# Will this change to a Trainium2 kernel pass its check?

The kernel runs 3 model parts in a row (loftr, wavlm, wan) on the 8 cores of one Trainium2 chip. It is written with Tile and Bass and kept as a source tree under src/, which a build step joins into one file. The check builds it, runs it in the instruction-level simulator with the race detector on, and compares the outputs with a reference. The source before the change passes.

## The change

~~~diff
--- a/src/common/collect.py
+++ b/src/common/collect.py
@@ -1,19 +1,22 @@
 from src.common.arena import Buf
-from src.common.kernel import BF16, P
+from src.common.kernel import BF16, CORES, P
 from src.common.matmul import chunks, transpose
 def plan(name, own, kt, first, last):
-    return [Buf(f"{name}_rowsout", (own, kt * P), BF16, first, last), Buf(f"{name}_all", (own, 8, kt * P), BF16, first, last)]
-def collect(k, name, y, bulk=True):
+    rows = Buf(f"{name}_rowsout", (own, kt * P), BF16, first, last)
+    return [rows, Buf(f"{name}_all", (own, CORES - 1, kt * P), BF16, first, last)]
+def collect(k, name, y, stream="zero"):
     kt, own = y.shape[1], y.shape[2]
-    rows, every = k.tile(f"{name}_rowsout"), k.tile(f"{name}_all")
+    rows, others = k.tile(f"{name}_rowsout"), k.tile(f"{name}_all")
     for a, n in chunks(kt, 8):
         ps = k.banks.tile([own, n * P], BF16, "rows")
         for i in range(n):
             transpose(k, ps[:, i * P : (i + 1) * P], y[:, a + i, :])
         k.nc.scalar.copy(out=rows[:, a * P : (a + n) * P], in_=ps[:])
-    k.exchange.gather(every[:], rows[:], "R p c -> S p R c", bulk)
+    k.exchange.to_zero(others[:], rows[:], stream)
 def store(k, name, out, cuts=None):
-    every = k.tile(f"{name}_all")
-    for rows, mine in cuts or [(slice(0, out.shape[0]), slice(0, every.shape[0]))]:
-        k.nc.sync.dma_start(out=out[rows, :].rearrange("(r c) f -> c r f", r=8), in_=every[mine])
+    mine, others = k.tile(f"{name}_rowsout"), k.tile(f"{name}_all")
+    for rows, own in cuts or [(slice(0, out.shape[0]), slice(0, mine.shape[0]))]:
+        dst = out[rows, :].rearrange("(r c) f -> c r f", r=CORES)
+        k.nc.sync.dma_start(out=dst[:, 0, :], in_=mine[own], cond=k.zero)
+        k.nc.sync.dma_start(out=dst[:, 1:, :], in_=others[own], cond=k.zero)
 
--- a/src/common/exchange.py
+++ b/src/common/exchange.py
@@ -1,5 +1,9 @@
 from contextlib import contextmanager
-from src.common.kernel import EVERY
+from concourse import mybir
+from concourse.libnrt import PhysicalAddress, get_dma_mask_from_physical, logical_to_physical_core_id
+from src.common.kernel import CORES, EVERY
+NODE = 128
+ARMS = 2 * NODE
 def gathering(dst, src, pattern):
     return dst, src, {"repeat": pattern}
 def scattering(dst, src, pattern):
@@ -25,8 +29,23 @@
         with self.round([t[0] for t in transfers], bulk) as r:
             for t in transfers:
                 r.send(t)
+        return r.cc.last_trigger
     def gather(self, dst, src, pattern, bulk=False):
-        self.together(gathering(dst, src, pattern), bulk=bulk)
+        return self.together(gathering(dst, src, pattern), bulk=bulk)
     def scatter(self, dst, src, pattern):
-        self.together(scattering(dst, src, pattern))
+        return self.together(scattering(dst, src, pattern))
+    def to_zero(self, dst, src, stream="zero"):
+        with self.k.tc.collective(replica_groups=EVERY, shared_outs=[dst], sems=1, stream=stream) as cc:
+            for arm in self.k.tc.SwitchCoreId([mybir.EngineType.Pool], n=ARMS):
+                rank = arm.logical % CORES
+                first = arm.logical - rank
+                there, mask = self._route(first, rank, arm.node_id_4)
+                if rank:
+                    cc.remote_dma(dst[:, rank - 1], src, remote_sem=cc.sems[0], pid=there.pnc, routing_id=there.rid, dma_engine_mask=mask)
+                else:
+                    total = sum(self._route(first, r, arm.node_id_4)[1].bit_count() for r in range(1, CORES))
+                    cc.wait_inc(cc.sems[0], total, acquire=[dst])
+    def _route(self, first, rank, node):
+        here, there = (logical_to_physical_core_id(core, node) for core in (first + rank, first))
+        return PhysicalAddress.from_phys(there, node_id=node), get_dma_mask_from_physical(here, there)
 
--- a/src/common/kernel.py
+++ b/src/common/kernel.py
@@ -10,7 +10,7 @@
     def __init__(self, tc, ins, outs):
         self.tc, self.nc, self.ins, self.outs = tc, tc.nc, ins, outs
         self.pid = self.nc.sync.partition_id()
-        self.odd = self.pid % 2
+        self.odd, self.zero = self.pid % 2, self.pid == 0
         self.arena = self.banks = self.spare = self.stream = self.exchange = self.consts = None
     def tile(self, name):
         return self.arena.tile(name)
--- a/src/common/qkv.py
+++ b/src/common/qkv.py
@@ -8,16 +8,14 @@
     _, stationary, kts, t = plain(copy)
     return lambda i, a, n: h[:, a // c : (a + n) // c, i, :], stationary, kts, t
 def feature_tile(k, h, w, col, evacuate):
-    (moving, _, kts, t), first = h, None
+    moving, _, kts, t = h
     for a, n in chunks(t, 512):
         ps = k.banks.tile([P, n], F32, "qk")
         for i in range(kts):
             x = moving(i, a, n)
             out = ps[:] if len(x.shape) == 2 else ps[:].rearrange("p (r c) -> p r c", r=x.shape[1])
-            one = k.nc.tensor.matmul(out, w[:, i, col : col + P], x, start=i == 0, stop=i == kts - 1)
-            first = first or one
+            k.nc.tensor.matmul(out, w[:, i, col : col + P], x, start=i == 0, stop=i == kts - 1)
         evacuate(a, ps)
-    return first
 def values(k, h, w, col, d, bias, out):
     _, stationary, kts, t = h
     wide = d + d // 2
--- a/src/common/tokenmlp.py
+++ b/src/common/tokenmlp.py
@@ -1,17 +1,15 @@
 from src.common.fmnorm import down
 from src.common.kernel import ACT, ALU, F32, P
 def project(k, pairs_of, n_tiles, t, done):
-    per, first = 512 // t, None
+    per = 512 // t
     for a in range(0, n_tiles, per):
         m = min(per, n_tiles - a)
         ps = k.banks.tile([P, m, t], F32, "proj")
         for i in range(m):
             pairs = list(pairs_of(a + i))
             for j, (lhsT, rhs) in enumerate(pairs):
-                one = k.nc.tensor.matmul(ps[:, i, :], lhsT, rhs, start=j == 0, stop=j == len(pairs) - 1)
-                first = first or one
+                k.nc.tensor.matmul(ps[:, i, :], lhsT, rhs, start=j == 0, stop=j == len(pairs) - 1)
         done(a, ps)
-    return first
 def cols(w, kt, n):
     return w[:, kt, n * P : (n + 1) * P]
 def gelu_into(k, pre, hid, bias):
--- a/src/loftr/attention.py
+++ b/src/loftr/attention.py
@@ -38,5 +38,5 @@
     send, got = k.tile("l_send"), k.tile("l_got")
     k.nc.vector.tensor_copy(out=send[:, :, 0:HEAD], in_=ps[:, 0:512].rearrange("p (s c) -> p s c", c=HEAD))
     k.nc.vector.tensor_copy(out=send[:, :, HEAD:], in_=ps[:, 512:T].rearrange("p (s c) -> p s c", c=TAIL))
-    k.exchange.scatter(got[:], send[:], "R p S c -> S p R c")
+    return k.exchange.scatter(got[:], send[:], "R p S c -> S p R c")
 
--- a/src/loftr/plan.py
+++ b/src/loftr/plan.py
@@ -9,10 +9,10 @@
     b = [
         *(Buf(f"l_in{i}", (P, KT * P), BF16, "first", "l.norm") for i in range(TILES)),
         Buf("l_n", (P, TILES, KT * P), BF16, "l.norm", "l.norm"),
-        Buf("l_own", (OWN, KT * P), BF16, "first", "l.norm"),
+        Buf("l_own", (OWN, KT * P), BF16, "start", "l.norm"),
         Buf("l_hT", (P, KT, T), BF16, "l.norm", "l.qkv"),
         Buf("l_res", (P, KT, OWN), F32, "l.norm", "l.proj"),
-        Buf("l_wqkv", (P, KT, 2 * D + 2 * D + WIDE), BF16, "first", "l.qkv"),
+        Buf("l_wqkv", (P, KT, 2 * D + 2 * D + WIDE), BF16, "start", "l.qkv"),
         Buf("l_bv", (1, WIDE), BF16, "first", "l.qkv"),
         Buf("l_low", (P, T), F32, "l.qkv", "l.qkv"),
         Buf("l_exp", (P, T), F32, "l.qkv", "l.qkv"),
--- a/src/loftr/tail.py
+++ b/src/loftr/tail.py
@@ -10,9 +10,8 @@
     def done(a, ps):
         span = slice(a, a + ps.shape[1])
         k.nc.vector.tensor_tensor(out=x1[:, span, :], in0=ps[:], in1=k.tile("l_res")[:, span, :], op=ALU.add)
-    first = tokenmlp.project(k, pairs, KT, OWN, done)
+    tokenmlp.project(k, pairs, KT, OWN, done)
     fmnorm.layernorm(k, "l_ln2", x1[:], k.tile("l_h2")[:], EPS, cols["g_m"], cols["b_m"])
-    return first
 def mlp(k, cols):
     h, wup, wdn, hid = k.tile("l_h2"), k.tile("l_wup"), k.tile("l_wdn"), k.tile("l_hid")
     x1, y, every = k.tile("l_x1"), k.tile("l_y"), k.tile("l_yall")
@@ -28,7 +27,7 @@
             k.nc.vector.tensor_tensor(out=out, in0=ps[:, :, cut], in1=x1[:, span, cut], op=ALU.add)
     tokenmlp.project(k, lambda n: ((tokenmlp.cols(wdn, i, n), hid[:, i, :]) for i in range(HIDDEN // P)), KT, OWN, done)
 def hand_over(k):
-    k.exchange.gather(k.tile("w_xT")[:], k.tile("l_y")[:], "R p k c -> S p R k c")
+    return k.exchange.gather(k.tile("w_xT")[:], k.tile("l_y")[:], "R p k c -> S p R k c")
 def output(k):
     every = k.tile("l_yall")
     k.nc.gpsimd.tensor_copy(out=every[:, :, 0:HEAD], in_=k.tile("l_y")[:])
--- a/src/main.py
+++ b/src/main.py
@@ -10,7 +10,7 @@
         spec |= {f"wan_w_{c}": (None, PAIR), f"wan_b_{c}": (PAIR,)}
     for c in ("g_qn", "g_kn", "g_ckn"):
         spec[f"wan_{c}"] = (PAIR,)
-    spec |= {"wan_w_mod": (None, ALL), "wan_b_mod": (ALL,), "wan_w_up": (None, ALL), "wan_b_up": (ALL,)}
+    spec |= {"wan_w_up": (None, ALL), "wan_b_up": (ALL,)}
     spec |= {"wan_w_down": (ALL, None), "wan_mem": ("hbm", None)}
     spec["wavlm_pos_bias"] = (PAIR, None)
     return spec
--- a/src/schedule.py
+++ b/src/schedule.py
@@ -39,74 +39,84 @@
     k.stream.at("first")
     k.l_cols = cols = l_plan.columns(k)
     headsplit.value_row(k, "l_bv", k.ins["loftr_b_v"], l_plan.D)
-    k.w_cols, k.n_cols = w_plan.columns(k), n_plan.columns(k)
-    headsplit.value_row(k, "w_bv", k.ins["wavlm_b_v"], w_plan.D)
-    headsplit.value_row(k, "n_bv", k.ins["wan_b_v"], n_plan.D)
-    k.stream.small("n_bcv", [(k.tile("n_bcv")[:], k.ins["wan_b_cv"].rearrange("(o n) -> o n", o=1))])
     k.stream.at("start")
     stage(k)
     l_norm.run(k, cols.turn())
     stage(k)
     l_attention.project(k, cols)
     stage(k)
-    l_attention.run(k)
+    gate = l_attention.run(k)
     stage(k)
-    warm(k, 12)
-    k.stream.at("l.proj", l_tail.project(k, cols))
+    warm(k, 16)
+    k.stream.at("l.proj", gate)
+    k.w_cols, k.n_cols = w_plan.columns(k), n_plan.columns(k)
+    headsplit.value_row(k, "w_bv", k.ins["wavlm_b_v"], w_plan.D)
+    headsplit.value_row(k, "n_bv", k.ins["wan_b_v"], n_plan.D)
+    k.stream.small("n_bcv", [(k.tile("n_bcv")[:], k.ins["wan_b_cv"].rearrange("(o n) -> o n", o=1))])
+    l_tail.project(k, cols)
     stage(k)
     l_tail.mlp(k, cols)
-    l_tail.hand_over(k)
+    k.gate = l_tail.hand_over(k)
 def wavlm(k):
+    stage(k)
     cols = k.w_cols.turn()
     k.n_cols.turn()
-    l_tail.output(k)
     w_tail.residual(k, cols)
     n_modulation.silu(k, k.n_cols)
     stage(k)
+    warm(k, 20)
+    k.stream.at("w.qkv", k.gate)
+    w_attention.project(k, cols)
+    stage(k)
+    l_tail.output(k)
+    gate = w_attention.run(k)
+    stage(k)
+    k.stream.at("w.proj", gate)
+    n_modulation.make(k, k.n_cols, 0)
     warm(k, 12)
-    k.stream.at("w.qkv", w_attention.project(k, cols))
-    stage(k)
-    w_attention.run(k)
-    stage(k)
-    l_tail.store_output(k)
-    n_modulation.make(k, k.n_cols)
-    stage(k)
-    warm(k, 4)
-    k.stream.at("w.proj", w_tail.project(k, cols))
+    w_tail.project(k, cols)
     stage(k)
     w_tail.mlp(k, cols)
     stage(k)
-    n_modulation.derive(k, k.n_cols)
+    n_modulation.derive_first(k)
+    l_tail.store_output(k)
     n_weights.effective(k)
-    n_tail.first_norm(k)
-    stage(k)
-    n_weights.biases(k, k.n_cols)
+    k.gate = n_tail.first_norm(k)
 def wan(k):
     cols = k.n_cols
     stage(k)
-    w_tail.output(k)
+    n_weights.biases(k, cols)
+    warm(k, 16)
     stage(k)
-    k.stream.at("n.qkv", n_attention.project(k))
+    k.stream.at("n.qkv", k.gate)
+    gate = n_attention.project(k)
     n_rope.tables(k)
     stage(k)
+    k.stream.at("n.rope", gate)
     n_memory.make(k, cols)
     stage(k)
-    k.stream.at("n.rope", n_attention.normalize(k))
+    n_attention.normalize(k)
     n_memory.share(k)
     stage(k)
-    n_attention.run(k)
+    w_tail.output(k)
+    n_modulation.make(k, cols, 1)
+    gate = n_attention.run(k)
+    stage(k)
+    k.stream.at("n.proj", gate)
+    n_modulation.derive_others(k, cols)
+    n_tail.residual(k)
+    n_memory.scale(k)
+    warm(k, 16)
+    n_tail.project(k)
     stage(k)
     w_tail.store_output(k)
-    n_memory.scale(k)
-    stage(k)
-    warm(k, 8)
-    k.stream.at("n.proj", n_tail.project(k))
     n_tail.queries(k, cols)
     stage(k)
     n_cross.run(k)
     stage(k)
     n_tail.output(k, cols)
     stage(k)
+    warm(k, 8)
     n_mlp.up(k, cols)
     stage(k)
     n_mlp.down_parts(k)
--- a/src/wan/attention.py
+++ b/src/wan/attention.py
@@ -7,29 +7,27 @@
 def project(k):
     h, w = qkv.gathered(k, k.tile("n_nT"), k.tile("n_nP")), k.tile("n_weff")
     bias, gain, sums = k.tile("n_bias"), k.tile("n_gain"), k.tile("n_sums")
-    firsts = []
     for i in range(4):
         one = slice(i, i + 1)
         def evacuate(a, ps):
             k.nc.scalar.activation(out=k.tile(f"n_sq{i}")[:], in_=ps[:], func=ACT.Square, bias=bias[:, one])
             k.nc.vector.tensor_scalar(out=k.tile(f"n_raw{i}")[:], in0=ps[:], scalar1=bias[:, one], scalar2=gain[:, one], op0=ALU.add, op1=ALU.mult)
-        firsts.append(qkv.feature_tile(k, h, w, i * P, evacuate))
+        qkv.feature_tile(k, h, w, i * P, evacuate)
     for i in (0, 1):
         ps = k.banks.tile([1, T], F32, "sums")
         k.nc.tensor.matmul(ps[:], k.consts.ones[:, 0:1], k.tile(f"n_sq{2 * i}")[:], start=True, stop=False)
         k.nc.tensor.matmul(ps[:], k.consts.half, k.tile(f"n_sq{2 * i + 1}")[:], start=False, stop=True)
         k.nc.vector.tensor_copy(out=sums[:, i, :], in_=ps[:])
-    k.exchange.gather(k.tile("n_sumall")[:], sums[:], "R p i c -> S (R p) i c")
+    trigger = k.exchange.gather(k.tile("n_sumall")[:], sums[:], "R p i c -> S (R p) i c")
     qkv.values(k, h, w, 4 * D, D, k.tile("n_bveff")[:], k.tile("n_v"))
-    return firsts[0]
+    return trigger
 def normalize(k):
-    every, root, firsts = k.tile("n_sumall"), k.tile("n_root"), []
+    every, root = k.tile("n_sumall"), k.tile("n_root")
     for i in (0, 1):
         ps = k.banks.tile([P, T], F32, "root")
-        firsts.append(k.nc.tensor.matmul(ps[:], k.consts.ones8, every[:, i, :], start=True, stop=True))
+        k.nc.tensor.matmul(ps[:], k.consts.ones8, every[:, i, :], start=True, stop=True)
         inv_root(k, root[:, i, :], ps[:], F, EPS)
     rope.turn(k, root)
-    return firsts[0]
 def run(k):
     probs = (k.tile("n_p0"), k.tile("n_p1"))
     for slot in (0, 1):
@@ -47,5 +45,5 @@
     for name, cols in (("A", slice(0, D)), ("B", slice(D, WIDE))):
         send = k.tile(f"n_send{name}")
         k.nc.scalar.copy(out=send[:], in_=attend.turned(k, out, cols, "turn")[:])
-    k.exchange.together(*(scattering(k.tile(f"n_got{s}")[:], k.tile(f"n_send{s}")[:], "R p (S c) -> S p R c") for s in "AB"))
+    return k.exchange.together(*(scattering(k.tile(f"n_got{s}")[:], k.tile(f"n_send{s}")[:], "R p (S c) -> S p R c") for s in "AB"))
 
--- a/src/wan/config.py
+++ b/src/wan/config.py
@@ -3,7 +3,7 @@
 KT, HALF, TILES, WIDE = F // P, F // P // 2, T // P, D + D // 2
 EPS, SCALE = 1e-6, 0.088388348
 OWN = T // CORES
-MODS = 6 * KT // CORES
+MODS = 2 * KT // CORES, 4 * KT // CORES
 UP = HIDDEN // CORES
 UP_TILES = [(a, min(P, UP - a)) for a in range(0, UP, P)]
 GROUP = 3
--- a/src/wan/mlp.py
+++ b/src/wan/mlp.py
@@ -36,6 +36,6 @@
             k.nc.tensor.matmul(ps[:], k.consts.eye, got[:, j, r], start=r == 0, stop=r == 7)
         k.nc.vector.tensor_tensor(out=t[:, span, :], in0=ps[:], in1=down(gate[:, span], OWN), op=ALU.mult)
         k.nc.vector.tensor_tensor(out=y[:, span, :], in0=t[:, span, :], in1=x2[:, span, :], op=ALU.add)
-    collect(k, "n", y[:], bulk=False)
+    collect(k, "n", y[:])
     store(k, "n", k.outs[2])
 
--- a/src/wan/modulation.py
+++ b/src/wan/modulation.py
@@ -2,24 +2,26 @@
 from src.wan.config import GATE1, GATE2, KT, MODS, SCALE1, SCALE2, SHIFT1
 def silu(k, cols):
     k.nc.scalar.activation(out=k.tile("n_silu")[:], in_=cols["cond"], func=ACT.Silu)
-def make(k, cols):
-    w, s, own = k.tile("n_wmod"), k.tile("n_silu"), k.tile("n_modown")
-    ps = k.spare.tile([P, MODS], F32, "mod")
-    for c in range(MODS):
+def make(k, cols, group):
+    w, s, own = k.tile(f"n_wmod{group}"), k.tile("n_silu"), k.tile(f"n_modown{group}")
+    n = MODS[group]
+    ps = k.spare.tile([P, n], F32, "mod")
+    for c in range(n):
         for i in range(KT):
             k.nc.tensor.matmul(ps[:, c : c + 1], w[:, i, c * P : (c + 1) * P], s[:, i : i + 1], start=i == 0, stop=i == KT - 1)
-    k.nc.vector.tensor_tensor(out=own[:], in0=ps[:], in1=cols["b_mod"], op=ALU.add)
-    k.exchange.gather(k.tile("n_mod")[:], own[:], "R p c -> S p R c")
+    k.nc.vector.tensor_tensor(out=own[:], in0=ps[:], in1=cols[f"b_mod{group}"], op=ALU.add)
+    k.exchange.gather(k.tile(f"n_mod{group}")[:], own[:], "R p c -> S p R c", bulk=True)
 def mod(k, which):
-    return k.tile("n_mod")[:].rearrange("p r c -> p (r c)")[:, which * KT : (which + 1) * KT]
+    group, at = (0, which) if which < 2 else (1, which - 2)
+    return k.tile(f"n_mod{group}")[:].rearrange("p r c -> p (r c)")[:, at * KT : (at + 1) * KT]
 GAIN1, GAIN2, BIAS1, BIAS2 = range(4)
 def derived(k, which):
-    return k.tile("n_modx")[:, which, :]
-def derive(k, cols):
-    v = k.nc.vector
-    for which, src in ((GAIN1, SCALE1), (GAIN2, SCALE2)):
-        v.tensor_scalar(out=derived(k, which), in0=mod(k, src), scalar1=1.0, scalar2=None, op0=ALU.add)
+    return k.tile(f"n_modx{which}")[:]
+def derive_first(k):
+    k.nc.vector.tensor_scalar(out=derived(k, GAIN1), in0=mod(k, SCALE1), scalar1=1.0, scalar2=None, op0=ALU.add)
+    k.nc.vector.tensor_copy(out=k.tile("n_shift")[:], in_=mod(k, SHIFT1))
+def derive_others(k, cols):
+    k.nc.vector.tensor_scalar(out=derived(k, GAIN2), in0=mod(k, SCALE2), scalar1=1.0, scalar2=None, op0=ALU.add)
     for which, gate, bias in ((BIAS1, GATE1, "b_o"), (BIAS2, GATE2, "b_down")):
-        v.tensor_tensor(out=derived(k, which), in0=mod(k, gate), in1=cols[bias], op=ALU.mult)
-    v.tensor_copy(out=k.tile("n_shift")[:], in_=mod(k, SHIFT1))
+        k.nc.vector.tensor_tensor(out=derived(k, which), in0=mod(k, gate), in1=cols[bias], op=ALU.mult)
 
--- a/src/wan/plan.py
+++ b/src/wan/plan.py
@@ -1,3 +1,4 @@
+from concourse import bass
 from src.common import attend, collect, fmnorm, headsplit, softmax, vectors
 from src.common.arena import Buf
 from src.common.kernel import BF16, F32, P
@@ -7,16 +8,19 @@
 QKV = 4 * D + WIDE
 def early():
     return [
-        Buf("n_wmod", (P, KT, MODS * P), BF16, "l.proj", "w.proj"),
-        Buf("n_silu", (P, KT), BF16, "w.qkv", "w.proj"),
-        Buf("n_modown", (P, MODS), F32, "w.proj", "w.proj"),
-        Buf("n_mod", (P, 8, MODS), F32, "w.proj", "n.out"),
-        Buf("n_modx", (P, 4, KT), F32, "w.proj", "n.out"),
+        Buf("n_wmod0", (P, KT, MODS[0] * P), BF16, "w.qkv", "w.proj"),
+        Buf("n_wmod1", (P, KT, MODS[1] * P), BF16, "n.rope", "n.attn"),
+        Buf("n_silu", (P, KT), BF16, "w.qkv", "n.attn"),
+        Buf("n_modown0", (P, MODS[0]), F32, "w.proj", "w.mlp"),
+        Buf("n_modown1", (P, MODS[1]), F32, "n.attn", "n.proj"),
+        Buf("n_mod0", (P, 8, MODS[0]), F32, "w.proj", "n.qkv"),
+        Buf("n_mod1", (P, 8, MODS[1]), F32, "n.attn", "n.out"),
+        *(Buf(f"n_modx{i}", (P, KT), F32, "n.attn" if i else "w.proj", "n.out") for i in range(4)),
         Buf("n_shift", (P, KT), BF16, "w.proj", "n.qkv"),
         Buf("n_mem", (P, KT * P), BF16, "w.proj", "n.rope"),
         Buf("n_memT", (P, KT, P), BF16, "n.rope", "n.rope"),
         Buf("n_wck", (P, KT, GROUP * D), BF16, "w.proj", "n.rope"),
-        Buf("n_wcv", (P, KT, GROUP * D), BF16, "w.proj", "n.rope"),
+        Buf("n_wcv", (P, KT, GROUP * D), BF16, "n.qkv", "n.rope"),
         Buf("n_bcv", (1, GROUP * D), BF16, "first", "n.rope"),
         Buf("n_bv", (1, WIDE), BF16, "first", "n.qkv"),
         Buf("n_bveff", (1, WIDE), BF16, "w.mlp", "n.qkv"),
@@ -63,11 +67,11 @@
 def tail():
     pairs = HEADS // 2
     return [
-        Buf("n_woA", (D, 8, F), BF16, "n.qkv", "n.proj"),
+        Buf("n_woA", (D, 8, F), BF16, "n.rope", "n.proj"),
         Buf("n_woB", (D // 2, 8, F), BF16, "n.rope", "n.proj"),
         Buf("n_wcq", (P, KT, F), BF16, "n.rope", "n.proj"),
         Buf("n_wco", (P, KT, F), BF16, "n.proj", "n.co"),
-        Buf("n_res", (P, KT, OWN), F32, "n.qkv", "n.proj"),
+        Buf("n_res", (P, KT, OWN), F32, "n.attn", "n.proj"),
         Buf("n_x1", (P, KT, OWN), F32, "n.proj", "n.co"),
         Buf("n_x1b", (P, KT, OWN), BF16, "n.proj", "n.proj"),
         Buf("n_cqraw", (P, KT, OWN), F32, "n.proj", "n.cross"),
@@ -92,6 +96,11 @@
     ] + fmnorm.plan("n_ln1", HALF, OWN, "w.mlp") + fmnorm.plan("n_ln2", KT, OWN, "n.co") + collect.plan("n", OWN, KT, "n.out", "n.out")
 def buffers():
     return early() + attention() + tail() + vectors.plan("n", 104, "first", "w.qkv", "n.out")
+def mod_slice(k, group):
+    n = MODS[group] * P
+    return bass.ds(k.pid * n + (2 * F if group else 0), n)
+def mod_columns(k, tile, group):
+    return [(tile[:], k.ins["wan_w_mod"][:, mod_slice(k, group)].rearrange("(kt p) c -> p kt c", p=P))]
 def loads():
     def rows(name):
         return lambda k, t: [(t[:], k.ins[name].rearrange("(kt p) c -> p kt c", p=P))]
@@ -100,7 +109,7 @@
     def down_rows(k, t):
         return [(t[0:n, i, :], k.ins["wan_w_down"][a : a + n, :]) for i, (a, n) in enumerate(UP_TILES)]
     return [
-        Load("n_wmod", rows("wan_w_mod")),
+        Load("n_wmod0", lambda k, t: mod_columns(k, t, 0)),
         Load("n_wraw", lambda k, t: headsplit.weight_pieces(k, t, D, *(k.ins[f"wan_w_{c}"] for c in "qkv"))),
         Load("n_trig", trig),
         Load("n_mem", lambda k, t: [(t[:], k.ins["wan_mem"][:, :])]),
@@ -108,6 +117,7 @@
         Load("n_wcv", rows("wan_w_cv")),
         Load("n_woA", lambda k, t: headsplit.head_rows(t[:], k.ins["wan_w_o"], D)),
         Load("n_woB", lambda k, t: headsplit.half_rows(t[:], k.ins["wan_w_o"], D)),
+        Load("n_wmod1", lambda k, t: mod_columns(k, t, 1)),
         Load("n_wcq", rows("wan_w_cq")),
         Load("n_wco", rows("wan_w_co")),
         Load("n_wup", rows("wan_w_up")),
@@ -116,7 +126,8 @@
 def columns(k):
     i = k.ins
     parts = [("cond", whole(i["wan_cond"].rearrange("o f -> (o f)")))]
-    parts += [(c, whole(i[f"wan_{c}"])) for c in ("b_mod", "b_o", "b_cq", "g_cqn", "b_co", "b_down", "b_up", "b_ck", "g_ckn")]
+    parts += [(c, whole(i[f"wan_{c}"])) for c in ("b_o", "b_cq", "g_cqn", "b_co", "b_down", "b_up", "b_ck", "g_ckn")]
+    parts += [(f"b_mod{g}", [(0, MODS[g] * P, i["wan_b_mod"][mod_slice(k, g)])]) for g in (0, 1)]
     parts += [(c, headsplit.columns(k, i[f"wan_{c}"], D, "q")) for c in ("b_q", "b_k", "g_qn", "g_kn")]
     return vectors.Columns(k, "n", parts)
 
--- a/src/wan/tail.py
+++ b/src/wan/tail.py
@@ -5,9 +5,11 @@
 from src.wan.config import EPS, F, GATE1, HALF, KT, OWN, SCALE, SENDS, SHIFT2
 from src.wan.modulation import BIAS1, GAIN2, derived, mod
 def first_norm(k):
+    y = k.tile("w_y")
+    fmnorm.layernorm(k, "n_ln1", y[:], k.tile("n_n")[:], EPS, xb=y[:])
+    return k.exchange.gather(k.tile("n_nT")[:], k.tile("n_n")[:], "R p k c -> S p R k c")
+def residual(k):
     y, res = k.tile("w_y"), k.tile("n_res")
-    fmnorm.layernorm(k, "n_ln1", y[:], k.tile("n_n")[:], EPS, xb=y[:])
-    k.exchange.gather(k.tile("n_nT")[:], k.tile("n_n")[:], "R p k c -> S p R k c")
     for half in (0, 1):
         span = slice(half * HALF, (half + 1) * HALF)
         k.nc.gpsimd.tensor_tensor(out=res[:, span, :], in0=y[:], in1=down(derived(k, BIAS1)[:, span], OWN), op=ALU.add)
@@ -22,7 +24,7 @@
         k.nc.vector.tensor_tensor(out=x1[:, span, :], in0=ps[:], in1=down(gate[:, span], OWN), op=ALU.mult)
         k.nc.vector.tensor_tensor(out=x1[:, span, :], in0=x1[:, span, :], in1=res[:, span, :], op=ALU.add)
         k.nc.scalar.copy(out=k.tile("n_x1b")[:, span, :], in_=x1[:, span, :])
-    return tokenmlp.project(k, pairs, KT, OWN, done)
+    tokenmlp.project(k, pairs, KT, OWN, done)
 def queries(k, cols):
     x, w, raw, sq, r, q = (k.tile(n) for n in ("n_x1b", "n_wcq", "n_cqraw", "n_cqsq", "n_cqr", "n_cq"))
     def done(a, ps):
@@ -42,5 +44,5 @@
     tokenmlp.project(k, lambda n: [(tokenmlp.cols(w, i, n), mix[:, i, :]) for i in range(KT)], KT, OWN, done)
     fmnorm.layernorm(k, "n_ln2", x2[:], k.tile("n_h")[:], EPS, derived(k, GAIN2), mod(k, SHIFT2))
     per, every, own = KT // SENDS, k.tile("n_hT"), k.tile("n_h")
-    k.exchange.together(*(gathering(every[:, i], own[:, i * per : (i + 1) * per, :], "R p k c -> S p R k c") for i in range(SENDS)))
+    return k.exchange.together(*(gathering(every[:, i], own[:, i * per : (i + 1) * per, :], "R p k c -> S p R k c") for i in range(SENDS)))
 
--- a/src/wavlm/attention.py
+++ b/src/wavlm/attention.py
@@ -7,10 +7,9 @@
         k.nc.vector.tensor_scalar(out=k.tile("w_q")[:], in0=ps[:], scalar1=cols["b_q"], scalar2=SCALE, op0=ALU.add, op1=ALU.mult)
     def k_out(a, ps):
         k.nc.vector.tensor_scalar(out=k.tile("w_k")[:], in0=ps[:], scalar1=cols["b_k"], scalar2=None, op0=ALU.add)
-    first = qkv.feature_tile(k, h, w, 0, q_out)
+    qkv.feature_tile(k, h, w, 0, q_out)
     qkv.feature_tile(k, h, w, 2 * D, k_out)
     qkv.values(k, h, w, 4 * D, D, k.tile("w_bv")[:], k.tile("w_v"))
-    return first
 def run(k):
     q, kk, bias = k.tile("w_q"), k.tile("w_k"), k.tile("w_hankel")
     flip, probs = k.consts.flip, (k.tile("w_p0"), k.tile("w_p1"))
@@ -38,5 +37,5 @@
     ps = attend.turned(k, out, slice(0, WIDE), "turn")
     send, got = k.tile("w_send"), k.tile("w_got")
     k.nc.vector.tensor_copy(out=send[:], in_=ps[:])
-    k.exchange.scatter(got[:], send[:], "R p (S c) -> S p R c")
+    return k.exchange.scatter(got[:], send[:], "R p (S c) -> S p R c")
 
--- a/src/wavlm/plan.py
+++ b/src/wavlm/plan.py
@@ -31,9 +31,9 @@
         Buf("w_y", (P, KT, OWN), BF16, "w.mlp", "n.proj"),
     ]
     for i in range(UP_PARTS):
-        b.append(Buf(f"w_wup{i}", (P, KT, HIDDEN // UP_PARTS), BF16, "w.qkv", "w.mlp"))
+        b.append(Buf(f"w_wup{i}", (P, KT, HIDDEN // UP_PARTS), BF16, ("l.proj", "l.proj", "w.qkv")[i], "w.mlp"))
     for i in range(DOWN_PARTS):
-        b.append(Buf(f"w_wdn{i}", (P, HIDDEN // P, KT * P // DOWN_PARTS), BF16, "w.proj", "w.mlp"))
+        b.append(Buf(f"w_wdn{i}", (P, HIDDEN // P, KT * P // DOWN_PARTS), BF16, ("w.qkv", "w.proj", "w.proj")[i], "w.mlp"))
     b += attend.plan("w", TILES, D, "w.attn") + softmax.plan("w", TILES, "w.attn") + fmnorm.plan("w_ln1", KT, OWN, "w.proj")
     b += fmnorm.plan("w_ln2", KT, OWN, "w.mlp") + collect.plan("w", OWN, KT, "n.qkv", "n.proj")
     return b + vectors.plan("w", 72, "first", "w.qkv", "w.mlp")
--- a/src/wavlm/tail.py
+++ b/src/wavlm/tail.py
@@ -14,9 +14,8 @@
 def project(k, cols):
     got, wo, x1 = k.tile("w_got"), k.tile("w_wo"), k.tile("w_x1")
     pairs = lambda n: ((wo[:, r, n * P : (n + 1) * P], got[:, r, :]) for r in range(8))
-    first = tokenmlp.project(k, pairs, KT, OWN, added(k, x1, k.tile("w_res")))
+    tokenmlp.project(k, pairs, KT, OWN, added(k, x1, k.tile("w_res")))
     fmnorm.layernorm(k, "w_ln1", x1[:], k.tile("w_h")[:], EPS, cols["g_a"], cols["b_a"], wide=k.tile("w_x2")[:])
-    return first
 def mlp(k, cols):
     h, hid, x2, x3 = k.tile("w_h"), k.tile("w_hid"), k.tile("w_x2"), k.tile("w_x3")
     k.nc.vector.tensor_tensor(out=x2[:], in0=x2[:], in1=down(cols["b_down"], OWN), op=ALU.add)
~~~

## Review

The diff rewrites the order of phases in src/schedule.py, moves warm, stage and stream.at, and gates stream.at by what the exchanges return instead of by a first matmul. In which order does src/schedule.py call stage, warm and stream.at around the changed hunk?

~~~text
$ cat -n src/schedule.py | sed -n '1,80p'
1	from contextlib import ExitStack
2	from src.common import consts, headsplit
3	from src.common.arena import Arena, Banks
4	from src.common.exchange import Exchange
5	from src.common.kernel import Kernel
6	from src.common.order import stage, warm
7	from src.common.stream import Stream
8	from src.loftr import attention as l_attention
9	from src.loftr import norm as l_norm
10	from src.loftr import plan as l_plan
11	from src.loftr import tail as l_tail
12	from src.wan import attention as n_attention
13	from src.wan import cross as n_cross
14	from src.wan import memory as n_memory
15	from src.wan import mlp as n_mlp
16	from src.wan import modulation as n_modulation
17	from src.wan import plan as n_plan
18	from src.wan import rope as n_rope
19	from src.wan import tail as n_tail
20	from src.wan import weights as n_weights
21	from src.wavlm import attention as w_attention
22	from src.wavlm import plan as w_plan
23	from src.wavlm import tail as w_tail
24	STAGES = ["first", "start", "l.norm", "l.qkv", "l.attn", "l.proj", "l.mlp", "w.qkv", "w.attn", "w.proj", "w.mlp"]
25	STAGES += ["n.qkv", "n.rope", "n.attn", "n.proj", "n.cross", "n.co", "n.up", "n.down", "n.out"]
26	def run(tc, ins, outs):
27	    with ExitStack() as stack:
28	        k = Kernel(tc, ins, outs)
29	        bufs = consts.plan("first", "n.out") + l_plan.buffers() + w_plan.buffers() + n_plan.buffers()
30	        k.arena = Arena(k, bufs, STAGES, stack)
31	        k.banks, k.spare = Banks(k.arena, range(0, 6), "m"), Banks(k.arena, (6, 7), "s")
32	        k.stream, k.exchange = Stream(k, l_plan.loads() + w_plan.loads() + n_plan.loads()), Exchange(k)
33	        k.nc.scalar.preload_act_table_set("natural_log_exp_and_others")
34	        k.consts = consts.Consts(k)
35	        loftr(k)
36	        wavlm(k)
37	        wan(k)
38	def loftr(k):
39	    k.stream.at("first")
40	    k.l_cols = cols = l_plan.columns(k)
41	    headsplit.value_row(k, "l_bv", k.ins["loftr_b_v"], l_plan.D)
42	    k.w_cols, k.n_cols = w_plan.columns(k), n_plan.columns(k)
43	    headsplit.value_row(k, "w_bv", k.ins["wavlm_b_v"], w_plan.D)
44	    headsplit.value_row(k, "n_bv", k.ins["wan_b_v"], n_plan.D)
45	    k.stream.small("n_bcv", [(k.tile("n_bcv")[:], k.ins["wan_b_cv"].rearrange("(o n) -> o n", o=1))])
46	    k.stream.at("start")
47	    stage(k)
48	    l_norm.run(k, cols.turn())
49	    stage(k)
50	    l_attention.project(k, cols)
51	    stage(k)
52	    l_attention.run(k)
53	    stage(k)
54	    warm(k, 12)
55	    k.stream.at("l.proj", l_tail.project(k, cols))
56	    stage(k)
57	    l_tail.mlp(k, cols)
58	    l_tail.hand_over(k)
59	def wavlm(k):
60	    cols = k.w_cols.turn()
61	    k.n_cols.turn()
62	    l_tail.output(k)
63	    w_tail.residual(k, cols)
64	    n_modulation.silu(k, k.n_cols)
65	    stage(k)
66	    warm(k, 12)
67	    k.stream.at("w.qkv", w_attention.project(k, cols))
68	    stage(k)
69	    w_attention.run(k)
70	    stage(k)
71	    l_tail.store_output(k)
72	    n_modulation.make(k, k.n_cols)
73	    stage(k)
74	    warm(k, 4)
75	    k.stream.at("w.proj", w_tail.project(k, cols))
76	    stage(k)
77	    w_tail.mlp(k, cols)
78	    stage(k)
79	    n_modulation.derive(k, k.n_cols)
80	    n_weights.effective(k)
~~~

schedule.py lines 24 to 25 give the stage names, and line 30 hands them with every Buf to Arena; stage, warm and Stream come from order.py and stream.py. Their bodies were not shown. From the Buf names in the diff: what does src/common/arena.py contain?

~~~text
$ grep -rnE '.*' src/common/arena.py
1:from dataclasses import dataclass
2:from concourse import bass, mybir
3:from src.common.kernel import BF16, F32
4:BANKS, BANK_BYTES = 8, 2048
5:SBUF_BYTES = 204 * 1024
6:SIZES = {F32: 4, BF16: 2, mybir.dt.int32: 4}
7:@dataclass
8:class Buf:
9:    name: str
10:    shape: tuple
11:    dtype: object
12:    born: str
13:    dies: str
14:    offset: int = -1
15:    @property
16:    def bytes(self):
17:        n = SIZES[self.dtype]
18:        for d in self.shape[1:]:
19:            n *= d
20:        return (n + 31) // 32 * 32
21:def first_fit(bufs, at):
22:    done = []
23:    for b in bufs:
24:        rivals = [d for d in done if at[d.born] <= at[b.dies] and at[b.born] <= at[d.dies]]
25:        spots = [0] + sorted(d.offset + d.bytes for d in rivals)
26:        b.offset = next(s for s in spots if all(s + b.bytes <= d.offset or d.offset + d.bytes <= s for d in rivals))
27:        done.append(b)
28:    return max(b.offset + b.bytes for b in done)
29:def place(bufs, stages):
30:    at = {s: i for i, s in enumerate(stages)}
31:    assert all(at[b.born] <= at[b.dies] for b in bufs), [b for b in bufs if at[b.born] > at[b.dies]]
32:    area = lambda b: b.bytes * (at[b.dies] - at[b.born] + 1)
33:    keys = [lambda b: -b.bytes, lambda b: -area(b), lambda b: (-(b.bytes // 8192), at[b.born]), lambda b: (-(b.bytes // 8192), -at[b.dies])]
34:    orders = [sorted(bufs, key=key) for key in keys]
35:    best = min(range(len(orders)), key=lambda i: first_fit(orders[i], at))
36:    peak = first_fit(orders[best], at)
37:    assert peak <= SBUF_BYTES, f"the plan needs {peak} bytes"
38:    return peak
39:class Arena:
40:    def __init__(self, k, bufs, stages, stack):
(59 lines in all)
~~~

Line 7 of schedule.py and the stream.at hunks of the diff name Stream: which queue carries a load, what does the gate of stream.at order, and when is a tile taken?

~~~text
$ cat -n src/common/stream.py | sed -n '1,70p'
1	from dataclasses import dataclass
2	from concourse import mybir
3	DEPTH = 5
4	@dataclass
5	class Load:
6	    name: str
7	    pieces: object
8	class Stream:
9	    def __init__(self, k, loads):
10	        self.k, self.loads, self.count = k, loads, 0
11	        self.ring = [k.tc.alloc_semaphore(f"stream{i}") for i in range(DEPTH)]
12	    def at(self, stage, gate=None):
13	        for load in self.loads:
14	            if self.k.arena.bufs[load.name].born == stage:
15	                self.issue(load, gate)
16	                gate = None
17	    def small(self, name, pieces):
18	        self.section(name, self.k.tile(name), pieces, self.k.tc.alloc_semaphore(name))
19	    def issue(self, load, gate=None):
20	        tile = self.k.tile(load.name)
21	        self.section(load.name, tile, list(load.pieces(self.k, tile)), self.ring[self.count % DEPTH], gate)
22	        self.count += 1
23	    def section(self, name, tile, pieces, sem, gate=None):
24	        with self.k.tc.tile_critical(name=f"load_{name}", done={(sem, 16 * len(pieces)): [tile[:]]}) as section:
25	            if gate is not None:
26	                info = mybir.DependencyInfo(mybir.DependencyClass.Sync, mybir.DependencyReason.DATA)
27	                self.k.tc.add_manual_dep(section, gate.ins.name, info, reason="queue policy")
28	            for dst, src in pieces:
29	                self.k.nc.sync.dma_start(out=dst, in_=src).then_inc(sem, 16)
~~~

The grep gave arena.py lines 1 to 40: tiles may share bytes when their stage intervals do not overlap. stream.py line 21 reuses DEPTH 5 semaphores for the loads that issue takes, and line 24 promises 16 per piece. Open hazards: a use outside its interval, and reuse of a ring semaphore. How does Arena hand out tiles?

~~~text
$ cat -n src/common/arena.py | sed -n '39,59p'
39	class Arena:
40	    def __init__(self, k, bufs, stages, stack):
41	        names = [b.name for b in bufs]
42	        assert len(set(names)) == len(names), [n for n in names if names.count(n) > 1]
43	        self.peak = place(bufs, stages)
44	        self.bufs, self.tiles = {b.name: b for b in bufs}, {}
45	        self.pool = stack.enter_context(k.tc.tile_pool(name="arena", bufs=1))
46	        self.psum = stack.enter_context(k.tc.tile_pool(name="banks", bufs=1, space=bass.MemoryType.PSUM))
47	    def tile(self, name):
48	        if name not in self.tiles:
49	            b = self.bufs[name]
50	            self.tiles[name] = self.pool.tile(list(b.shape), b.dtype, name=name, tag=name, offset=b.offset)
51	        return self.tiles[name]
52	class Banks:
53	    def __init__(self, arena, banks, label):
54	        self.arena, self.banks, self.label, self.n = arena, list(banks), label, 0
55	    def tile(self, shape, dtype=F32, what="ps"):
56	        bank = self.banks[self.n % len(self.banks)]
57	        self.n += 1
58	        name = f"{self.label}_{what}_{self.n}"
59	        return self.arena.psum.tile(list(shape), dtype, name=name, tag=name, offset=bank * BANK_BYTES)
~~~

The diff adds mod_slice, a column slice whose offset depends on k.pid, and changes the loads. src/wan/plan.py holds the wan tiles of the diff: which intervals does it list near the changed hunks?

~~~text
$ cat -n src/wan/plan.py | sed -n '1,80p'
1	from src.common import attend, collect, fmnorm, headsplit, softmax, vectors
2	from src.common.arena import Buf
3	from src.common.kernel import BF16, F32, P
4	from src.common.stream import Load
5	from src.common.vectors import whole
6	from src.wan.config import D, F, GROUP, HALF, HEADS, KT, MEM, MODS, OWN, SENDS, T, TILES, UP, UP_TILES, WIDE
7	QKV = 4 * D + WIDE
8	def early():
9	    return [
10	        Buf("n_wmod", (P, KT, MODS * P), BF16, "l.proj", "w.proj"),
11	        Buf("n_silu", (P, KT), BF16, "w.qkv", "w.proj"),
12	        Buf("n_modown", (P, MODS), F32, "w.proj", "w.proj"),
13	        Buf("n_mod", (P, 8, MODS), F32, "w.proj", "n.out"),
14	        Buf("n_modx", (P, 4, KT), F32, "w.proj", "n.out"),
15	        Buf("n_shift", (P, KT), BF16, "w.proj", "n.qkv"),
16	        Buf("n_mem", (P, KT * P), BF16, "w.proj", "n.rope"),
17	        Buf("n_memT", (P, KT, P), BF16, "n.rope", "n.rope"),
18	        Buf("n_wck", (P, KT, GROUP * D), BF16, "w.proj", "n.rope"),
19	        Buf("n_wcv", (P, KT, GROUP * D), BF16, "w.proj", "n.rope"),
20	        Buf("n_bcv", (1, GROUP * D), BF16, "first", "n.rope"),
21	        Buf("n_bv", (1, WIDE), BF16, "first", "n.qkv"),
22	        Buf("n_bveff", (1, WIDE), BF16, "w.mlp", "n.qkv"),
23	        Buf("n_ckraw", (P, GROUP, P), F32, "n.rope", "n.rope"),
24	        Buf("n_cksq", (P, GROUP, P), BF16, "n.rope", "n.rope"),
25	        Buf("n_ckown", (P, GROUP, P), BF16, "n.rope", "n.attn"),
26	        Buf("n_cvown", (P, GROUP * D), BF16, "n.rope", "n.attn"),
27	        Buf("n_cksum", (1, P), F32, "n.rope", "n.attn"),
28	        Buf("n_ckall", (8, P), F32, "n.rope", "n.proj"),
29	        Buf("n_ckr", (P, 2, P), F32, "n.proj", "n.proj"),
30	        Buf("n_ck", (P, 8, GROUP, P), BF16, "n.rope", "n.cross"),
31	        Buf("n_cv", (P, 8, GROUP * D), BF16, "n.rope", "n.cross"),
32	        Buf("n_trig", (P, 2, TILES, D // 2), BF16, "w.proj", "n.qkv"),
33	        Buf("n_trig2", (P, 2, TILES, D // 2, 2), BF16, "n.qkv", "n.qkv"),
34	        Buf("n_cos", (P, T), BF16, "n.qkv", "n.rope"),
35	        Buf("n_sin", (P, T), BF16, "n.qkv", "n.rope"),
36	        Buf("n_wraw", (P, KT, QKV), BF16, "w.proj", "n.qkv"),
37	        Buf("n_wtmp", (P, QKV), F32, "w.mlp", "n.qkv"),
38	        Buf("n_weff", (P, HALF, QKV), BF16, "w.mlp", "n.qkv"),
39	        Buf("n_bias", (P, 4), F32, "w.mlp", "n.qkv"),
40	        Buf("n_gain", (P, 4), F32, "w.mlp", "n.qkv"),
41	    ]
42	def attention():
43	    b = [
44	        Buf("n_n", (P, HALF, OWN), BF16, "w.mlp", "n.qkv"),
45	        Buf("n_nT", (P, 8, HALF, OWN), BF16, "w.mlp", "n.qkv"),
46	        Buf("n_nP", (P, HALF, T), BF16, "n.qkv", "n.qkv"),
47	        Buf("n_v", (P, TILES, WIDE + 2), BF16, "n.qkv", "n.attn"),
48	        Buf("n_sums", (1, 2, T), F32, "n.qkv", "n.rope"),
49	        Buf("n_sumall", (8, 2, T), F32, "n.qkv", "n.rope"),
50	        Buf("n_root", (P, 2, T), F32, "n.rope", "n.rope"),
51	        Buf("n_sendA", (D, T), BF16, "n.attn", "n.proj"),
52	        Buf("n_sendB", (D // 2, T), BF16, "n.attn", "n.proj"),
53	        Buf("n_gotA", (D, 8, OWN), BF16, "n.attn", "n.proj"),
54	        Buf("n_gotB", (D // 2, 8, OWN), BF16, "n.attn", "n.proj"),
55	        Buf("n_p0", (P, TILES, T), BF16, "n.attn", "n.attn"),
56	        Buf("n_p1", (P, TILES, T), BF16, "n.attn", "n.attn"),
57	    ]
58	    for i in range(4):
59	        b += [Buf(f"n_sq{i}", (P, T), BF16, "n.qkv", "n.qkv"), Buf(f"n_raw{i}", (P, T), BF16, "n.qkv", "n.rope")]
60	        b += [Buf(f"n_c{i}", (P, T), BF16, "n.rope", "n.rope"), Buf(f"n_s{i}", (P, T), BF16, "n.rope", "n.rope")]
61	        b += [Buf(f"n_qk{i}", (P, T), BF16, "n.rope", "n.attn")]
62	    return b + attend.plan("n", TILES, D, "n.attn") + softmax.plan("n", TILES, "n.attn")
63	def tail():
64	    pairs = HEADS // 2
65	    return [
66	        Buf("n_woA", (D, 8, F), BF16, "n.qkv", "n.proj"),
67	        Buf("n_woB", (D // 2, 8, F), BF16, "n.rope", "n.proj"),
68	        Buf("n_wcq", (P, KT, F), BF16, "n.rope", "n.proj"),
69	        Buf("n_wco", (P, KT, F), BF16, "n.proj", "n.co"),
70	        Buf("n_res", (P, KT, OWN), F32, "n.qkv", "n.proj"),
71	        Buf("n_x1", (P, KT, OWN), F32, "n.proj", "n.co"),
72	        Buf("n_x1b", (P, KT, OWN), BF16, "n.proj", "n.proj"),
73	        Buf("n_cqraw", (P, KT, OWN), F32, "n.proj", "n.cross"),
74	        Buf("n_cqsq", (P, KT, OWN), BF16, "n.proj", "n.cross"),
75	        Buf("n_cqr", (P, OWN), F32, "n.proj", "n.cross"),
76	        Buf("n_cq", (P, KT, OWN), BF16, "n.proj", "n.cross"),
77	        Buf("n_cmax", (P, pairs), F32, "n.cross", "n.cross"),
78	        Buf("n_csum", (P, pairs), F32, "n.cross", "n.cross"),
79	        Buf("n_cp", (P, pairs, MEM), BF16, "n.cross", "n.cross"),
80	        Buf("n_cpT", (P, pairs, 2, P), BF16, "n.cross", "n.cross"),
~~~

arena.py line 50 gives each tile a fixed offset once. The plan lines confirm n_silu, n_mod and n_woA as the diff states. l_tail.output moves from before w.qkv into w.attn, and l_tail.store_output moves behind w_tail.mlp. Until which stage do l_y, l_yall and the collect tiles of loftr live?

~~~text
$ cat -n src/loftr/plan.py | sed -n '8,67p'
8	def buffers():
9	    b = [
10	        *(Buf(f"l_in{i}", (P, KT * P), BF16, "first", "l.norm") for i in range(TILES)),
11	        Buf("l_n", (P, TILES, KT * P), BF16, "l.norm", "l.norm"),
12	        Buf("l_own", (OWN, KT * P), BF16, "first", "l.norm"),
13	        Buf("l_hT", (P, KT, T), BF16, "l.norm", "l.qkv"),
14	        Buf("l_res", (P, KT, OWN), F32, "l.norm", "l.proj"),
15	        Buf("l_wqkv", (P, KT, 2 * D + 2 * D + WIDE), BF16, "first", "l.qkv"),
16	        Buf("l_bv", (1, WIDE), BF16, "first", "l.qkv"),
17	        Buf("l_low", (P, T), F32, "l.qkv", "l.qkv"),
18	        Buf("l_exp", (P, T), F32, "l.qkv", "l.qkv"),
19	        Buf("l_bq1", (P, 2), F32, "l.qkv", "l.qkv"),
20	        Buf("l_q", (P, T), BF16, "l.qkv", "l.attn"),
21	        Buf("l_k", (P, T), BF16, "l.qkv", "l.attn"),
22	        Buf("l_v", (P, TILES, WIDE + 2), BF16, "l.qkv", "l.attn"),
23	        Buf("l_p0", (P, TILES, T), BF16, "l.attn", "l.attn"),
24	        Buf("l_p1", (P, TILES, T), BF16, "l.attn", "l.attn"),
25	        Buf("l_send", (WIDE, 8, OWN), BF16, "l.attn", "l.attn"),
26	        Buf("l_got", (WIDE, 8, OWN), BF16, "l.attn", "l.proj"),
27	        Buf("l_wo", (WIDE, 8, KT * P), BF16, "start", "l.proj"),
28	        Buf("l_x1", (P, KT, OWN), F32, "l.proj", "l.mlp"),
29	        Buf("l_h2", (P, KT, OWN), BF16, "l.proj", "l.mlp"),
30	        Buf("l_wup", (P, KT, HIDDEN), BF16, "start", "l.mlp"),
31	        Buf("l_wdn", (P, HIDDEN // P, KT * P), BF16, "start", "l.mlp"),
32	        Buf("l_pre", (P, HIDDEN // P, OWN), F32, "l.mlp", "l.mlp"),
33	        Buf("l_hid", (P, HIDDEN // P, OWN), BF16, "l.mlp", "l.mlp"),
34	        Buf("l_y", (P, KT, HEAD), BF16, "l.mlp", "w.proj"),
35	        Buf("l_yall", (P, KT, OWN), BF16, "l.mlp", "w.qkv"),
36	    ]
37	    b += tokennorm.plan("l_ln", TILES, "l.norm") + attend.plan("l", TILES, D, "l.attn") + fmnorm.plan("l_ln2", KT, OWN, "l.proj")
38	    b += collect.plan("l", OWN, KT, "l.mlp", "w.proj")
39	    return b + vectors.plan("l", 64, "first", "l.norm", "l.mlp")
40	def x_rows(i):
41	    return lambda k, t: [(t[:], k.ins["loftr_x"][i * P : (i + 1) * P, :])]
42	def loads():
43	    def rows(name):
44	        return lambda k, t: [(t[:], k.ins[name].rearrange("(kt p) c -> p kt c", p=P))]
45	    return [
46	        *(Load(f"l_in{i}", x_rows(i)) for i in range(TILES)),
47	        Load("l_wqkv", lambda k, t: headsplit.weight_pieces(k, t, D, *(k.ins[f"loftr_w_{c}"] for c in "qkv"))),
48	        Load("l_own", own_rows),
49	        Load("l_wo", lambda k, t: headsplit.head_rows(t[0:D], k.ins["loftr_w_o"], D) + headsplit.half_rows(t[D:WIDE], k.ins["loftr_w_o"], D)),
50	        Load("l_wup", rows("loftr_w_mup")),
51	        Load("l_wdn", rows("loftr_w_mdown")),
52	    ]
53	def columns(k):
54	    i = k.ins
55	    parts = [(c, whole(i[f"loftr_{c}"])) for c in ("g_a", "b_a", "b_o", "g_m", "b_m", "b_mup", "b_mdown")]
56	    parts += [(c, headsplit.columns(k, i[f"loftr_{c}"], D, "q")) for c in ("b_q", "b_k")]
57	    return vectors.Columns(k, "l", parts)
~~~

The diff also moves w_tail.output into n.attn and changes births of w_wup and w_wdn. Until which stage do w_y, w_x3 and the tiles that w_tail.output reads live, and what order do the wavlm loads have?

~~~text
$ cat -n src/wavlm/plan.py | sed -n '6,65p'
6	from src.common.vectors import whole
7	from src.wavlm.config import BIAS_MID, BLOCK, D, HIDDEN, KT, OWN, T, TILES, WIDE
8	UP_PARTS, DOWN_PARTS = 3, 3
9	def buffers():
10	    b = [
11	        Buf("w_xT", (P, 8, KT, OWN), BF16, "l.mlp", "w.qkv"),
12	        Buf("w_xP", (P, KT, T), BF16, "w.qkv", "w.qkv"),
13	        Buf("w_wqkv", (P, KT, 4 * D + WIDE), BF16, "l.proj", "w.qkv"),
14	        Buf("w_bv", (1, WIDE), BF16, "first", "w.qkv"),
15	        Buf("w_hankel", (P, 2, 3 * P), BF16, "l.proj", "w.attn"),
16	        Buf("w_q", (P, T), BF16, "w.qkv", "w.attn"),
17	        Buf("w_k", (P, T), BF16, "w.qkv", "w.attn"),
18	        Buf("w_v", (P, TILES, WIDE + 2), BF16, "w.qkv", "w.attn"),
19	        Buf("w_p0", (P, TILES, BLOCK), BF16, "w.attn", "w.attn"),
20	        Buf("w_p1", (P, TILES, BLOCK), BF16, "w.attn", "w.attn"),
21	        Buf("w_send", (WIDE, T), BF16, "w.attn", "w.attn"),
22	        Buf("w_got", (WIDE, 8, OWN), BF16, "w.attn", "w.proj"),
23	        Buf("w_wo", (WIDE, 8, KT * P), BF16, "l.proj", "w.proj"),
24	        Buf("w_res", (P, KT, OWN), F32, "w.qkv", "w.proj"),
25	        Buf("w_x1", (P, KT, OWN), F32, "w.proj", "w.proj"),
26	        Buf("w_x2", (P, KT, OWN), F32, "w.proj", "w.mlp"),
27	        Buf("w_h", (P, KT, OWN), BF16, "w.proj", "w.mlp"),
28	        Buf("w_pre", (P, HIDDEN // P, OWN), F32, "w.mlp", "w.mlp"),
29	        Buf("w_hid", (P, HIDDEN // P, OWN), BF16, "w.mlp", "w.mlp"),
30	        Buf("w_x3", (P, KT, OWN), F32, "w.mlp", "w.mlp"),
31	        Buf("w_y", (P, KT, OWN), BF16, "w.mlp", "n.proj"),
32	    ]
33	    for i in range(UP_PARTS):
34	        b.append(Buf(f"w_wup{i}", (P, KT, HIDDEN // UP_PARTS), BF16, "w.qkv", "w.mlp"))
35	    for i in range(DOWN_PARTS):
36	        b.append(Buf(f"w_wdn{i}", (P, HIDDEN // P, KT * P // DOWN_PARTS), BF16, "w.proj", "w.mlp"))
37	    b += attend.plan("w", TILES, D, "w.attn") + softmax.plan("w", TILES, "w.attn") + fmnorm.plan("w_ln1", KT, OWN, "w.proj")
38	    b += fmnorm.plan("w_ln2", KT, OWN, "w.mlp") + collect.plan("w", OWN, KT, "n.qkv", "n.proj")
39	    return b + vectors.plan("w", 72, "first", "w.qkv", "w.mlp")
40	def hankel(k, tile):
41	    src = k.ins["wavlm_pos_bias"]
42	    first = BIAS_MID - (2 * P - 1)
43	    out = []
44	    for slot, head in ((0, k.odd * 2), (1, 1)):
45	        row = src[bass.ds(head, 1), first : first + 1]
46	        out.append((tile[:, slot, :], bass.AP(row.tensor, row.offset, [[1, P], [1, 3 * P]])))
47	    return out
48	def block(name, i, parts):
49	    def pieces(k, tile):
50	        src = k.ins[name].rearrange("(kt p) c -> p kt c", p=P)
51	        n = src.shape[2] // parts
52	        return [(tile[:], src[:, :, i * n : (i + 1) * n])]
53	    return pieces
54	def loads():
55	    out = [
56	        Load("w_wqkv", lambda k, t: headsplit.weight_pieces(k, t, D, *(k.ins[f"wavlm_w_{c}"] for c in "qkv"))),
57	        Load("w_hankel", hankel),
58	        Load("w_wo", lambda k, t: headsplit.head_rows(t[0:D], k.ins["wavlm_w_o"], D) + headsplit.half_rows(t[D:WIDE], k.ins["wavlm_w_o"], D)),
59	    ]
60	    out += [Load(f"w_wup{i}", block("wavlm_w_up", i, UP_PARTS)) for i in range(UP_PARTS)]
61	    return out + [Load(f"w_wdn{i}", block("wavlm_w_down", i, DOWN_PARTS)) for i in range(DOWN_PARTS)]
62	def columns(k):
63	    i = k.ins
64	    parts = [(c, whole(i[f"wavlm_{c}"])) for c in ("b_o", "g_a", "b_a", "b_up", "b_down", "g_m", "b_m")]
65	    parts += [(c, headsplit.columns(k, i[f"wavlm_{c}"], D, "q")) for c in ("b_q", "b_k")]
~~~

The diff calls collective with sems=1 and stream="zero", remote_dma and wait_inc with a total of mask bits. Where does the library define these and name shared_outs?

~~~text
$ grep -rnE 'def (collective|remote_dma|wait_inc|SwitchCoreId|get_dma_mask_from_physical|logical_to_physical_core_id|last_trigger|_?barrier\w*)|shared_outs|last_trigger|node_id_4' lib/concourse
(library or docs, not printed)
~~~

src/loftr/plan.py line 38 ends l_rowsout and l_all at w.proj and line 35 ends l_yall at w.qkv, yet the diff uses them in w.mlp and w.attn; wavlm lines 28 to 31 begin w_pre, w_hid, w_x3 and w_y at w.mlp. How the library orders shared_outs, counts increments and reuses a semaphore stays open. Which sizes do the constants give these tiles?

~~~text
$ grep -rnE '^(F|T|D|P|KT|HEAD|OWN|HIDDEN|UP|UP_TILES|GROUP|MODS|EPS|BLOCK|SENDS|CORES|PARTS|BF16|HEADS|TAIL)\b.* = ' src
src/wan/config.py:2:T, MEM, D, F, HIDDEN, HEADS = 512, 256, 128, 1536, 4480, 12
src/wan/config.py:3:KT, HALF, TILES, WIDE = F // P, F // P // 2, T // P, D + D // 2
src/wan/config.py:4:EPS, SCALE = 1e-6, 0.088388348
src/wan/config.py:5:OWN = T // CORES
src/wan/config.py:6:MODS = 6 * KT // CORES
src/wan/config.py:7:UP = HIDDEN // CORES
src/wan/config.py:8:UP_TILES = [(a, min(P, UP - a)) for a in range(0, UP, P)]
src/wan/config.py:9:GROUP = 3
src/wan/config.py:10:SENDS = 3
src/wavlm/config.py:2:T, D, F, HIDDEN, BLOCK = 512, 64, 768, 3072, 256
src/wavlm/config.py:3:KT, TILES, WIDE = F // P, T // P, D + D // 2
src/wavlm/config.py:4:EPS, SCALE = 1e-5, 0.125
src/wavlm/config.py:5:OWN = T // CORES
src/common/headsplit.py:3:GROUP = 3
src/common/kernel.py:6:P = 128
src/common/kernel.py:7:CORES = 8
src/loftr/config.py:2:T, D, F, HIDDEN = 640, 64, 768, 1536
src/loftr/config.py:3:KT, TILES, WIDE = F // P, T // P, D + D // 2
src/loftr/config.py:4:EPS, FLOOR = 1e-5, 1e-6
src/loftr/config.py:5:HEAD, TAIL = 512 // CORES, (T - 512) // CORES
src/loftr/config.py:6:OWN = HEAD + TAIL
~~~

The plans of lines 37 to 39 in the loftr and wavlm files add, between them, tiles from attend, softmax, fmnorm, collect, tokennorm and vectors; schedule.py line 29 adds those of consts. Which shapes and stages do they have, so that the first-fit placement can be followed for l_all and l_rowsout?

~~~text
$ grep -rnE 'Buf\(|def plan' src/common
src/common/fmnorm.py:3:def plan(name, kt, t, stage):
src/common/fmnorm.py:5:        Buf(f"{name}_xb", (P, kt, t), BF16, stage, stage),
src/common/fmnorm.py:6:        Buf(f"{name}_c", (P, kt, t), F32, stage, stage),
src/common/fmnorm.py:7:        Buf(f"{name}_sq", (P, kt, t), BF16, stage, stage),
src/common/fmnorm.py:8:        Buf(f"{name}_r", (P, 2, t), F32, stage, stage),
src/common/consts.py:15:def plan(first, last):
src/common/consts.py:16:    return [Buf("consts", (P, len(NAMES) * P), BF16, first, last), Buf("ones", (P, P), BF16, first, last), Buf("half", (P, 1), BF16, first, last), Buf("minus", (1, P), BF16, first, last), Buf("scalars", (P, len(SCALARS)), F32, first, last), Buf("eights", (8, 3, P), F32, first, last)]
src/common/tokennorm.py:4:def plan(name, tiles, stage):
src/common/tokennorm.py:5:    return [Buf(f"{name}_st", (P, tiles, 2, 6), F32, stage, stage), Buf(f"{name}_mv", (P, tiles, 4), F32, stage, stage)]
src/common/vectors.py:3:def plan(layer, rows, first, used, last):
src/common/vectors.py:4:    return [Buf(f"{layer}_rows", (P, P), BF16, first, used), Buf(f"{layer}_cols", (P, rows), F32, used, last)]
src/common/collect.py:4:def plan(name, own, kt, first, last):
src/common/collect.py:5:    return [Buf(f"{name}_rowsout", (own, kt * P), BF16, first, last), Buf(f"{name}_all", (own, 8, kt * P), BF16, first, last)]
src/common/attend.py:4:def plan(name, tiles, d, stage):
src/common/attend.py:5:    return [Buf(f"{name}_mix", (P, tiles, d + d // 2), BF16, stage, stage), Buf(f"{name}_rec", (P, tiles, 2), F32, stage, stage)]
src/common/softmax.py:3:def plan(name, tiles, stage):
src/common/softmax.py:6:        out += [Buf(f"{name}_max{slot}", (P, tiles), F32, stage, stage), Buf(f"{name}_maxb{slot}", (P, tiles), BF16, stage, stage)]
src/common/softmax.py:7:        out += [Buf(f"{name}_top{slot}", (1, tiles * P), BF16, stage, stage)]
~~~

With F 768, l_rowsout has 1536 bytes, l_all 7*1536=10752, w_pre 24*64*4=6144, w_hid 3072 and w_ln2_c 6*64*4=1536. The plan frees the first two at w.mlp, where the others begin; whether bytes coincide depends on the placement. Does w_tail.mlp take these tiles before the moved store_output?

~~~text
$ cat -n src/wavlm/tail.py | sed -n '1,50p'
1	from src.common import fmnorm, tokenmlp
2	from src.common.collect import collect, store
3	from src.common.fmnorm import down
4	from src.common.kernel import ALU, P
5	from src.wavlm.config import EPS, HIDDEN, KT, OWN
6	from src.wavlm.plan import DOWN_PARTS, UP_PARTS
7	def added(k, out, res):
8	    def done(a, ps):
9	        span = slice(a, a + ps.shape[1])
10	        k.nc.vector.tensor_tensor(out=out[:, span, :], in0=ps[:], in1=res[:, span, :], op=ALU.add)
11	    return done
12	def residual(k, cols):
13	    k.nc.vector.tensor_tensor(out=k.tile("w_res")[:], in0=k.tile("l_y")[:], in1=down(cols["b_o"], OWN), op=ALU.add)
14	def project(k, cols):
15	    got, wo, x1 = k.tile("w_got"), k.tile("w_wo"), k.tile("w_x1")
16	    pairs = lambda n: ((wo[:, r, n * P : (n + 1) * P], got[:, r, :]) for r in range(8))
17	    first = tokenmlp.project(k, pairs, KT, OWN, added(k, x1, k.tile("w_res")))
18	    fmnorm.layernorm(k, "w_ln1", x1[:], k.tile("w_h")[:], EPS, cols["g_a"], cols["b_a"], wide=k.tile("w_x2")[:])
19	    return first
20	def mlp(k, cols):
21	    h, hid, x2, x3 = k.tile("w_h"), k.tile("w_hid"), k.tile("w_x2"), k.tile("w_x3")
22	    k.nc.vector.tensor_tensor(out=x2[:], in0=x2[:], in1=down(cols["b_down"], OWN), op=ALU.add)
23	    ups, downs = [k.tile(f"w_wup{i}") for i in range(UP_PARTS)], [k.tile(f"w_wdn{i}") for i in range(DOWN_PARTS)]
24	    per = HIDDEN // P // UP_PARTS
25	    up = lambda n: ((tokenmlp.cols(ups[n // per], i, n % per), h[:, i, :]) for i in range(KT))
26	    tokenmlp.project(k, up, HIDDEN // P, OWN, tokenmlp.gelu_into(k, k.tile("w_pre"), hid, cols["b_up"]))
27	    few = KT // DOWN_PARTS
28	    dn = lambda n: ((tokenmlp.cols(downs[n // few], i, n % few), hid[:, i, :]) for i in range(HIDDEN // P))
29	    tokenmlp.project(k, dn, KT, OWN, added(k, x3, x2))
30	    fmnorm.layernorm(k, "w_ln2", x3[:], k.tile("w_y")[:], EPS, cols["g_m"], cols["b_m"])
31	def output(k):
32	    collect(k, "w", k.tile("w_y")[:])
33	def store_output(k):
34	    store(k, "w", k.outs[1])
~~~

The choice among the four orders of arena.py lines 33 to 36 needs the late wan tiles too, which may set the peak. Which sizes and intervals do the remaining tiles of src/wan/plan.py have?

~~~text
$ cat -n src/wan/plan.py | sed -n '80,122p'
80	        Buf("n_cpT", (P, pairs, 2, P), BF16, "n.cross", "n.cross"),
81	        Buf("n_cmix", (P, KT, OWN), BF16, "n.cross", "n.co"),
82	        Buf("n_x2", (P, KT, OWN), F32, "n.co", "n.out"),
83	        Buf("n_h", (P, KT, OWN), BF16, "n.co", "n.up"),
84	        Buf("n_hT", (P, SENDS, 8, KT // SENDS, OWN), BF16, "n.co", "n.up"),
85	        Buf("n_wup", (P, KT, UP), BF16, "n.proj", "n.up"),
86	        Buf("n_wdn", (P, len(UP_TILES), F), BF16, "n.proj", "n.down"),
87	        Buf("n_hid", (P, len(UP_TILES), T), BF16, "n.up", "n.down"),
88	        Buf("n_part", (P, SENDS, 8, KT // SENDS, OWN), BF16, "n.down", "n.out"),
89	        Buf("n_parts", (P, SENDS, 8, KT // SENDS, OWN), BF16, "n.down", "n.out"),
90	        Buf("n_y", (P, KT, OWN), BF16, "n.out", "n.out"),
91	        Buf("n_ysum", (P, KT, OWN), F32, "n.out", "n.out"),
92	    ] + fmnorm.plan("n_ln1", HALF, OWN, "w.mlp") + fmnorm.plan("n_ln2", KT, OWN, "n.co") + collect.plan("n", OWN, KT, "n.out", "n.out")
93	def buffers():
94	    return early() + attention() + tail() + vectors.plan("n", 104, "first", "w.qkv", "n.out")
95	def loads():
96	    def rows(name):
97	        return lambda k, t: [(t[:], k.ins[name].rearrange("(kt p) c -> p kt c", p=P))]
98	    def trig(k, t):
99	        return [(t[:, i], k.ins[f"wan_{c}"].rearrange("(n p) c -> p n c", p=P)) for i, c in enumerate(("cos", "sin"))]
100	    def down_rows(k, t):
101	        return [(t[0:n, i, :], k.ins["wan_w_down"][a : a + n, :]) for i, (a, n) in enumerate(UP_TILES)]
102	    return [
103	        Load("n_wmod", rows("wan_w_mod")),
104	        Load("n_wraw", lambda k, t: headsplit.weight_pieces(k, t, D, *(k.ins[f"wan_w_{c}"] for c in "qkv"))),
105	        Load("n_trig", trig),
106	        Load("n_mem", lambda k, t: [(t[:], k.ins["wan_mem"][:, :])]),
107	        Load("n_wck", rows("wan_w_ck")),
108	        Load("n_wcv", rows("wan_w_cv")),
109	        Load("n_woA", lambda k, t: headsplit.head_rows(t[:], k.ins["wan_w_o"], D)),
110	        Load("n_woB", lambda k, t: headsplit.half_rows(t[:], k.ins["wan_w_o"], D)),
111	        Load("n_wcq", rows("wan_w_cq")),
112	        Load("n_wco", rows("wan_w_co")),
113	        Load("n_wup", rows("wan_w_up")),
114	        Load("n_wdn", down_rows),
115	    ]
116	def columns(k):
117	    i = k.ins
118	    parts = [("cond", whole(i["wan_cond"].rearrange("o f -> (o f)")))]
119	    parts += [(c, whole(i[f"wan_{c}"])) for c in ("b_mod", "b_o", "b_cq", "g_cqn", "b_co", "b_down", "b_up", "b_ck", "g_ckn")]
120	    parts += [(c, headsplit.columns(k, i[f"wan_{c}"], D, "q")) for c in ("b_q", "b_k", "g_qn", "g_kn")]
121	    return vectors.Columns(k, "n", parts)
~~~

w_tail.mlp takes w_hid, w_x3, w_pre, w_y and calls layernorm for w_ln2 at lines 21 to 30, before the moved store_output. Two of the late wan tiles are n_wup 12*560*2=13440 and n_wdn 5*1536*2=15360 bytes, from n.proj. The four complete placements were not worked out. Question for the check: does this late read make a cycle with a tile of w.mlp?

## Verdict

1. The change moves l_tail.store_output from w.proj to behind w_tail.mlp and l_tail.output into w.attn. src/loftr/plan.py line 38 still ends l_rowsout and l_all at w.proj; line 35 still ends l_yall at w.qkv.
2. Before, the store preceded w_tail.mlp, so no tile born at w.mlp had been taken. Now w_tail.mlp takes w_hid, w_x3, w_pre and w_y first (src/wavlm/tail.py 21-30), and w_ln2 tiles likely in layernorm.
3. arena.py line 24 lets these share bytes with l_all. By bytes, partly worked: l_all lies at 110592 to 121344, and w_ln2_c (1536) likely at 119552. By line 33's third order, l_all lies at 36864 to 47616 and w_pre (6144) likely at 37632. Which order wins was not computed; in the order by death an overlap is less sure.
4. The later tile then likely waits for release of l_all, whose last reader, the store, stands behind work that needs the later tile: a cycle. This weighs most.
5. l_yall is used past w.qkv, but before w_attention.run, so likely harmless.
6. n_modown, n_mod, n_silu, n_res, n_woA and n_wcv have intervals that match their new places.
7. Open: library counting of remote_dma and wait_inc in to_zero, core routing and the bodies of stage and warm were not read, and the reuse of the ring of five semaphores in stream.py was not followed; weighed lower.

Forecast: deadlock.

## The check

~~~text
tile_stack_loftr_wavlm_wan.py: 37 modules, 1397 lines
E   concourse.bass_interp.DeadlockException: Deadlock detected!
E   Tile w_pre_1513 (needed by I-1563, InstTensorTensor from src/common/tokenmlp.py:19) is waiting for a slot of tag 'w_pre' (without tag= or offset=, a tile's tag is its name) of pool 'arena' (bufs=1); live tiles on the bytes of that tag's free slots: l_all_940.
E   If tiles on the same bytes must be live at the same time, give one of them other bytes, for example with offset= or a larger ring window.
Core 0 deadlocked waiting for tile slot w_pre_1513 (space=SB, bytes=786432, tag=Some("w_pre_arena_97")) in I-1563
Core 0 deadlocked waiting for tile slot w_pre_1513 (space=SB, bytes=786432, tag=Some("w_pre_arena_97")) in I-1614
Core 0 deadlocked waiting for tile slot w_pre_1513 (space=SB, bytes=786432, tag=Some("w_pre_arena_97")) in I-1665
(cores stuck: [0]; every core's waits and its program are in check.log)
1 failed
~~~

## Finding the cause

The check printed a build deadlock: w_pre waits for bytes where l_all is live. The third order of arena.py line 33 had put these two together in the partial work. Does ending the loftr collect tiles at w.mlp, and l_yall at w.attn, where the moved code uses them, remove the cycle?

Tile's scheduler names w_pre, needed by the tensor operation of src/common/tokenmlp.py line 19, as waiting for bytes held by l_all. src/loftr/plan.py line 38 plans l_rowsout and l_all from l.mlp to w.proj, so arena.py line 24 may place w_pre, born at w.mlp, on them. The change moved l_tail.store_output behind w_tail.mlp without changing that line. The store that reads l_all stands behind w_tail.mlp, which needs w_pre, so l_all is not released and w_pre has no slot. The change also moved l_tail.output into w.attn, so the collect tiles now begin there, while line 35 ends l_yall at w.qkv, one stage before its last use. That second interval is equally stale, though not named by the message.

~~~diff
--- a/src/loftr/plan.py
+++ b/src/loftr/plan.py
@@ -32,10 +32,10 @@
         Buf("l_pre", (P, HIDDEN // P, OWN), F32, "l.mlp", "l.mlp"),
         Buf("l_hid", (P, HIDDEN // P, OWN), BF16, "l.mlp", "l.mlp"),
         Buf("l_y", (P, KT, HEAD), BF16, "l.mlp", "w.proj"),
-        Buf("l_yall", (P, KT, OWN), BF16, "l.mlp", "w.qkv"),
+        Buf("l_yall", (P, KT, OWN), BF16, "l.mlp", "w.attn"),
     ]
     b += tokennorm.plan("l_ln", TILES, "l.norm") + attend.plan("l", TILES, D, "l.attn") + fmnorm.plan("l_ln2", KT, OWN, "l.proj")
-    b += collect.plan("l", OWN, KT, "l.mlp", "w.proj")
+    b += collect.plan("l", OWN, KT, "w.attn", "w.mlp")
     return b + vectors.plan("l", 64, "first", "l.norm", "l.mlp")
 def x_rows(i):
     return lambda k, t: [(t[:], k.ins["loftr_x"][i * P : (i + 1) * P, :])]
~~~

The build likely completes, since l_rowsout and l_all no longer share bytes with any tile planned at w.mlp, and the 8 cores then likely match the reference. The remaining risks are the placement limit of 204 KiB and the unread semaphore handling of to_zero.

~~~text
tile_stack_loftr_wavlm_wan.py: 37 modules, 1397 lines
E   ValueError: After the barrier signal I-950 (src/common/exchange.py:38), the core of switch_core_id arm 4 can reach the next signal on the same semaphore, I-2276 (src/common/exchange.py:38), without waiting for the barrier, which an arm waits for. Cores that wait may then go on too early. On that path, issue one of the tc.collective's transfers or signals, or call its wait_entry_barrier.
1 failed
~~~

The build no longer reports w_pre; it now refuses the barrier of to_zero, because one arm can reach the next signal of exchange.py line 38 without waiting for the barrier. Where does the library describe wait_entry_barrier?

~~~text
$ grep -rnE wait_entry_barrier lib/concourse/tile.py
(library or docs, not printed)
~~~

The message names line 38 of src/common/exchange.py. Which calls does each arm of to_zero issue?

~~~text
$ cat -n src/common/exchange.py | sed -n '1,52p'
1	from contextlib import contextmanager
2	from concourse import mybir
3	from concourse.libnrt import PhysicalAddress, get_dma_mask_from_physical, logical_to_physical_core_id
4	from src.common.kernel import CORES, EVERY
5	NODE = 128
6	ARMS = 2 * NODE
7	def gathering(dst, src, pattern):
8	    return dst, src, {"repeat": pattern}
9	def scattering(dst, src, pattern):
10	    return dst, src, {"rearrange": pattern}
11	class Round:
12	    def __init__(self, cc):
13	        self.cc, self.n = cc, 0
14	    def send(self, transfer):
15	        dst, src, pattern = transfer
16	        sem = self.cc.sems[self.n]
17	        self.n += 1
18	        inc = self.cc.remote_dma_broadcast_einops(dst, src, remote_sem=sem, **pattern)
19	        self.cc.wait_inc(sem, inc, acquire=[dst])
20	class Exchange:
21	    def __init__(self, k):
22	        self.k = k
23	    @contextmanager
24	    def round(self, dsts, bulk=False):
25	        stream = "bulk" if bulk else None
26	        with self.k.tc.collective(replica_groups=EVERY, shared_outs=list(dsts), sems=len(dsts), stream=stream) as cc:
27	            yield Round(cc)
28	    def together(self, *transfers, bulk=False):
29	        with self.round([t[0] for t in transfers], bulk) as r:
30	            for t in transfers:
31	                r.send(t)
32	        return r.cc.last_trigger
33	    def gather(self, dst, src, pattern, bulk=False):
34	        return self.together(gathering(dst, src, pattern), bulk=bulk)
35	    def scatter(self, dst, src, pattern):
36	        return self.together(scattering(dst, src, pattern))
37	    def to_zero(self, dst, src, stream="zero"):
38	        with self.k.tc.collective(replica_groups=EVERY, shared_outs=[dst], sems=1, stream=stream) as cc:
39	            for arm in self.k.tc.SwitchCoreId([mybir.EngineType.Pool], n=ARMS):
40	                rank = arm.logical % CORES
41	                first = arm.logical - rank
42	                there, mask = self._route(first, rank, arm.node_id_4)
43	                if rank:
44	                    cc.remote_dma(dst[:, rank - 1], src, remote_sem=cc.sems[0], pid=there.pnc, routing_id=there.rid, dma_engine_mask=mask)
45	                else:
46	                    total = sum(self._route(first, r, arm.node_id_4)[1].bit_count() for r in range(1, CORES))
47	                    cc.wait_inc(cc.sems[0], total, acquire=[dst])
48	    def _route(self, first, rank, node):
49	        here, there = (logical_to_physical_core_id(core, node) for core in (first + rank, first))
50	        return PhysicalAddress.from_phys(there, node_id=node), get_dma_mask_from_physical(here, there)
~~~

exchange.py lines 43 to 47: a rank above 0 sends, rank 0 calls wait_inc and no transfer. The grep pointed to tile.py lines 1200, 1214 and 2572. What does the entry-barrier wait do, and may it be called inside a switch arm?

~~~text
$ cat -n lib/concourse/tile.py | sed -n '1165,1240p'
(library or docs, not printed)
~~~

Line 2572, from the same grep, asks for the call ahead of a switch. Under which condition does the library reject or accept arms with and without the wait?

~~~text
$ cat -n lib/concourse/tile.py | sed -n '2530,2600p'
(library or docs, not printed)
~~~

The refusal names the next signal on the same semaphore. Where do the library sources and the stubs speak of that refusal or of the arms that must wait?

~~~text
$ grep -rnE 'barrier signal|entry barrier|entry_barrier' lib/concourse
(library or docs, not printed)
~~~

The docstring in tile.py says that a transfer carries the barrier wait and that wait_entry_barrier is meant for a core that begins its basic block with something other than a transfer; the assertion at line 2567 speaks of a tc.Switch over partition ids in which some arms skip the wait. The grep pointed to tree_scatter.py line 376. Does that kernel call the wait inside an arm that only receives?

~~~text
$ cat -n lib/concourse/kernels/custom_comms/tree_scatter.py | sed -n '350,425p'
(library or docs, not printed)
~~~

Yes: tree_scatter.py lines 373 to 376 call wait_entry_barrier inside the arm of a core that sends nothing. The arm at exchange.py lines 45 to 47 lacks it. Does adding it there satisfy the build, and do the 8 cores then match the reference?

The ValueError names I-950 and I-2276, two signals made at src/common/exchange.py line 38, and switch arm 4. In to_zero, added by the change, a rank above 0 issues cc.remote_dma at line 44, and a transfer carries the entry-barrier wait. The arm of rank 0, lines 45 to 47, calls wait_inc, which executes nothing itself here, and no transfer. Arm 4 is likely a physical number whose logical rank is 0. That core can therefore signal the barrier of the next collective on the same semaphore before it has consumed the signals of this one. The docstring of wait_entry_barrier in lib/concourse/tile.py offers it to a core that begins its basic block with something other than a transfer.

~~~diff
--- a/src/common/exchange.py
+++ b/src/common/exchange.py
@@ -43,6 +43,7 @@
                 if rank:
                     cc.remote_dma(dst[:, rank - 1], src, remote_sem=cc.sems[0], pid=there.pnc, routing_id=there.rid, dma_engine_mask=mask)
                 else:
+                    cc.wait_entry_barrier(synchronizes=[dst])
                     total = sum(self._route(first, r, arm.node_id_4)[1].bit_count() for r in range(1, CORES))
                     cc.wait_inc(cc.sems[0], total, acquire=[dst])
     def _route(self, first, rank, node):
~~~

The refusal of I-950 and I-2276 likely goes away, because both kinds of arm now wait for the entry barrier. The run on 8 cores then likely passes; the count of remote increments against the mask bits is the part that remains unproved.

~~~text
tile_stack_loftr_wavlm_wan.py: 37 modules, 1398 lines
Relative error of output 0 in the simulator: 2.915e-03
Relative error of output 1 in the simulator: 8.245e-03
Relative error of output 2 in the simulator: 7.909e-03
1 passed
~~~

The fix was run again with one part left out at a time (lines of the changed kernel):
- src/common/exchange.py:46: needed; without it: E   ValueError: After the barrier signal I-950 (src/common/exchange.py:38), the core of switch_core_id arm 4 can reach the next signal on the same semaphore, I-2276 (src/common/exchange.py:38), withou
- src/loftr/plan.py:35: not needed, the check passes without it.
- src/loftr/plan.py:38: needed; without it: E   concourse.bass_interp.DeadlockException: Deadlock detected!

What is left of the fix, which passes:

~~~diff
--- a/src/common/exchange.py
+++ b/src/common/exchange.py
@@ -43,6 +43,7 @@
                 if rank:
                     cc.remote_dma(dst[:, rank - 1], src, remote_sem=cc.sems[0], pid=there.pnc, routing_id=there.rid, dma_engine_mask=mask)
                 else:
+                    cc.wait_entry_barrier(synchronizes=[dst])
                     total = sum(self._route(first, r, arm.node_id_4)[1].bit_count() for r in range(1, CORES))
                     cc.wait_inc(cc.sems[0], total, acquire=[dst])
     def _route(self, first, rank, node):
--- a/src/loftr/plan.py
+++ b/src/loftr/plan.py
@@ -35,7 +35,7 @@
         Buf("l_yall", (P, KT, OWN), BF16, "l.mlp", "w.qkv"),
     ]
     b += tokennorm.plan("l_ln", TILES, "l.norm") + attend.plan("l", TILES, D, "l.attn") + fmnorm.plan("l_ln2", KT, OWN, "l.proj")
-    b += collect.plan("l", OWN, KT, "l.mlp", "w.proj")
+    b += collect.plan("l", OWN, KT, "w.attn", "w.mlp")
     return b + vectors.plan("l", 64, "first", "l.norm", "l.mlp")
 def x_rows(i):
     return lambda k, t: [(t[:], k.ins["loftr_x"][i * P : (i + 1) * P, :])]
~~~

## Why

The change moves l_tail.store_output behind w_tail.mlp in src/schedule.py, while src/loftr/plan.py line 38 still ends l_all at w.proj. The arena gave w_pre, born at w.mlp, bytes of l_all, so Tile's scheduler found l_all live and no slot for w_pre. Leaving the line 38 part out of the fix brought a deadlock back. The runs do not separate its new birth from its new end.

The first try slipped by mending the intervals alone: the rank 0 arm of to_zero issued no transfer and no wait_entry_barrier, and the build refused this until src/common/exchange.py line 46 was added.

In these runs the build deadlocked with l_all planned to w.proj and stored after w_tail.mlp, and no deadlock was reported where its planned interval reached the stage of its store.

Read before the verdict: src/schedule.py:1-80, src/common/stream.py:1-70, src/common/arena.py:39-59, src/wan/plan.py:1-80, src/loftr/plan.py:8-67, src/wavlm/plan.py:6-65, src/wavlm/tail.py:1-50, src/wan/plan.py:80-122.
